# Will this change to a Trainium2 kernel pass its check?

The kernel runs 3 model parts in a row (tinystar, lstm, stablelm) on the 8 cores of one Trainium2 chip. It is written with Tile and Bass and kept as a source tree under src/, which a build step joins into one file. The check builds it, runs it in the instruction-level simulator with the race detector on, and compares the outputs with a reference. The source before the change passes.

## The change

~~~diff
--- a/src/common/stream.py
+++ b/src/common/stream.py
@@ -2,7 +2,7 @@
 from src.common.ring import SLOT, SLOTS
 from src.common.types import BF16
 SEMAPHORES = 12
-IN_FLIGHT = 3
+IN_FLIGHT = 2
 RUN = 1536
 class Load:
     def __init__(self, name, shape, parts, spot=None, at=0, run=RUN):
--- a/src/late.py
+++ b/src/late.py
@@ -2,7 +2,7 @@
 from src.tinystar import handover
 LATE = """
     d0 r0 d1 k2 w1  r1 p0 d2 k1  s r2 d3 b1 k1 b1  r3 o b4 d4 p2 b1  b4 r4 b4  b1 d5 b1 p3 b1  r5 d6 p4 y2-5
-    b4 r6 b5 d7 p5  r7 p6 v y5-7 c b1 p7 b1
+    b4 r6 b5 d7 p5  r7 p6 v y5-7 c v b1 p7 b1
 """
 def late_layers(core, lstm, keys, angles, y0, outs):
     attention = kept = None
~~~

## Review

The diff lowers IN_FLIGHT from 3 to 2 in src/common/stream.py and adds a "v" step to the second line of LATE in src/late.py. This look reads src/late.py from its first line to learn what the step "v" runs and which steps surround it. What does each letter of LATE call, and does a second "v" find work left?

~~~text
$ cat -n src/late.py | sed -n '1,70p'
1	from src.stablelm.layer import Attention
2	from src.tinystar import handover
3	LATE = """
4	    d0 r0 d1 k2 w1  r1 p0 d2 k1  s r2 d3 b1 k1 b1  r3 o b4 d4 p2 b1  b4 r4 b4  b1 d5 b1 p3 b1  r5 d6 p4 y2-5
5	    b4 r6 b5 d7 p5  r7 p6 v y5-7 c b1 p7 b1
6	"""
7	def late_layers(core, lstm, keys, angles, y0, outs):
8	    attention = kept = None
9	    for piece in LATE.split():
10	        kind, _, value = piece[0], None, piece[1:]
11	        if kind == "d":
12	            lstm.drive(int(value))
13	        elif kind == "r":
14	            lstm.step(int(value))
15	        elif kind == "p":
16	            lstm.project(int(value))
17	        elif kind == "s":
18	            lstm.share()
19	            attention = Attention(core, keys, angles, lstm.early, lambda: lstm.open(7, 8))
20	        elif kind == "k":
21	            keys.turn_groups(int(value), "SS" if attention else "VS")
22	        elif kind == "b":
23	            attention.emit(int(value))
24	        elif kind == "w":
25	            core.warm(int(value), "odd")
26	        elif kind == "o":
27	            kept = handover.send_output(core, y0)
28	        elif kind == "c":
29	            lstm.store_early(outs[1])
30	            handover.store_output(core, kept, outs[0])
31	        elif kind == "y":
32	            first, stop = value.split("-")
33	            lstm.send(int(first), int(stop))
34	        elif kind == "v":
35	            lstm.store(outs[1])
36	    attention.store(outs[2])
37	    lstm.store(outs[1])
~~~

Lines 34 to 37 show that "v" calls lstm.store(outs[1]), which line 37 calls again after the loop; the new "v" stands after "y5-7" and "c". Whether it finds work left was not shown by those lines. Following lstm.store, lstm.send and IN_FLIGHT from there: where are store, send, store_early and IN_FLIGHT defined and used in src?

~~~text
$ grep -rnE 'IN_FLIGHT|def store|def send|\.store\(|\.send\(|store_early|def share|SEMAPHORES|def emit|late_layers|def open' src
src/tinystar/handover.py:11:def open_handover(core):
src/tinystar/handover.py:17:def send_input(core, y0, exchange):
src/tinystar/handover.py:27:    marks = exchange.send(parts, "R p f -> S p R f")
src/tinystar/handover.py:29:def send_output(core, y0):
src/tinystar/handover.py:32:    ToFirst(core, [(rows[:, :], lambda rank: slots[rank])]).send([y0[:]])
src/tinystar/handover.py:34:def store_output(core, rows, out):
src/tinystar/project.py:29:    (mark,) = exchange.send([mine[:]], "R (j m) f -> S (R m) j f", sizes={"m": 16})
src/schedule.py:7:from src.late import late_layers
src/schedule.py:43:        late_layers(core, Lstm(core, loaded, xt), keys, angles, y0, outs)
src/common/stream.py:4:SEMAPHORES = 12
src/common/stream.py:5:IN_FLIGHT = 3
src/common/stream.py:16:        self.landed = [core.tc.alloc_semaphore(f"landed{i}") for i in range(SEMAPHORES)]
src/common/stream.py:18:    def open(self, name, mark):
src/common/stream.py:44:        landed = self.landed[self.count % SEMAPHORES]
src/common/stream.py:53:        if len(self.sections) > IN_FLIGHT:
src/common/stream.py:54:            earlier = self.sections[-1 - IN_FLIGHT].name
src/common/exchange.py:10:    def send(self, parts, pattern, sizes=None):
src/common/exchange.py:37:    def send(self, parts):
src/common/exchange.py:49:def store_on_first(core, engine, out, source):
src/lstm/step.py:51:    def share(self, mine):
src/lstm/step.py:52:        (mark,) = self.exchange.send([mine[:]], "R p f -> S p R f")
src/lstm/output.py:28:def share_rows(core, mine, fill):
src/lstm/output.py:33:    (mark,) = exchange.send([flat], "R (c j) f -> S (j c) R f", sizes={"c": 8})
src/lstm/output.py:36:def store_early_rows(core, rows, out):
src/lstm/layer.py:4:from src.lstm.output import EARLY, order_inputs, own_inputs, project_rows, rows_on_first, share_rows, store_early_rows
src/lstm/layer.py:29:    def share(self):
src/lstm/layer.py:31:    def open(self, first, stop):
src/lstm/layer.py:35:    def send(self, first, stop):
src/lstm/layer.py:37:        ToFirst(self.core, [slots]).send([part])
src/lstm/layer.py:38:    def store(self, out):
src/lstm/layer.py:42:    def store_early(self, out):
src/lstm/layer.py:43:        store_early_rows(self.core, self.early, out)
src/late.py:7:def late_layers(core, lstm, keys, angles, y0, outs):
src/late.py:29:            lstm.store_early(outs[1])
src/late.py:33:            lstm.send(int(first), int(stop))
src/late.py:35:            lstm.store(outs[1])
src/late.py:36:    attention.store(outs[2])
src/late.py:37:    lstm.store(outs[1])
src/stablelm/output.py:13:    def open(self):
src/stablelm/output.py:16:    def send(self, mix):
(46 lines in all)
~~~

The grep placed IN_FLIGHT at src/common/stream.py lines 5, 53 and 54, with SEMAPHORES at lines 4, 16 and 44, and Lstm.store at src/lstm/layer.py line 38. This look reads the stream class for the use of IN_FLIGHT. What do the sections, semaphores and ring slots guard, and which count depends on three sections being in flight?

~~~text
$ cat -n src/common/stream.py | sed -n '1,80p'
1	from src.common.order import SYNC
2	from src.common.ring import SLOT, SLOTS
3	from src.common.types import BF16
4	SEMAPHORES = 12
5	IN_FLIGHT = 3
6	RUN = 1536
7	class Load:
8	    def __init__(self, name, shape, parts, spot=None, at=0, run=RUN):
9	        self.name, self.shape, self.parts, self.spot, self.at, self.run = name, shape, parts, spot, at, run
10	class Gate:
11	    def __init__(self, name):
12	        self.name = name
13	class Stream:
14	    def __init__(self, core, items):
15	        self.core, self.items, self.next, self.slot, self.count = core, list(items), 0, 0, 0
16	        self.landed = [core.tc.alloc_semaphore(f"landed{i}") for i in range(SEMAPHORES)]
17	        self.tiles, self.marks, self.gate, self.sections = {}, {}, None, []
18	    def open(self, name, mark):
19	        self.marks[name] = mark
20	    def start(self, name):
21	        while name not in self.tiles:
22	            self._step()
23	    def run_ahead(self, count):
24	        for _ in range(count):
25	            if self.next == len(self.items) or (isinstance(self.items[self.next], Gate) and self.items[self.next].name not in self.marks):
26	                return
27	            self._step()
28	    def get(self, name, ahead=4):
29	        self.start(name)
30	        self.run_ahead(ahead)
31	        return self.tiles[name]
32	    def _step(self):
33	        item, core = self.items[self.next], self.core
34	        self.next += 1
35	        if isinstance(item, Gate):
36	            self.gate = self.marks[item.name]
37	            return
38	        if item.spot is None:
39	            spot, at = "ring", self.slot % SLOTS * SLOT
40	            self.slot += 1
41	        else:
42	            spot, at = item.spot, item.at
43	        tile = core.arena.tile(spot, item.shape, BF16, at=at, name=f"w_{item.name}")
44	        landed = self.landed[self.count % SEMAPHORES]
45	        self.count += 1
46	        done = {(landed, 16 * len(item.parts)): [tile[:]]}
47	        with core.tc.tile_critical(name=f"load_{item.name}", done=done) as section:
48	            for pick, source in item.parts:
49	                core.nc.sync.dma_start(out=pick(tile), in_=source, max_dma_last_dim=item.run).then_inc(landed, 16)
50	        if self.gate is not None:
51	            core.tc.add_manual_dep(section, self.gate.ins.name, SYNC, reason="bulk loads wait for the exchange")
52	        self.sections.append(section)
53	        if len(self.sections) > IN_FLIGHT:
54	            earlier = self.sections[-1 - IN_FLIGHT].name
55	            core.tc.add_manual_dep(section, earlier, SYNC, reason="an exchange queues behind all loads in flight")
56	        self.tiles[item.name] = tile
57	def whole(tile):
58	    return tile[:]
~~~

The earlier grep put Lstm.store at src/lstm/layer.py line 38, and whether a repeated "v" finds work left is still open. What does store write, does it change any state that the closing store on line 37 of src/late.py would need, and what do the sent slots hold?

~~~text
$ cat -n src/lstm/layer.py | sed -n '1,60p'
1	from src.common.exchange import ToFirst, store_on_first
2	from src.common.types import BF16, P
3	from src.lstm.config import SEQS, STEPS
4	from src.lstm.output import EARLY, order_inputs, own_inputs, project_rows, rows_on_first, share_rows, store_early_rows
5	from src.lstm.state import turn_state
6	from src.lstm.step import Gates, NextState
7	class Lstm:
8	    def __init__(self, core, loaded, xt):
9	        self.core, self.xt = core, xt
10	        state, self.cell = turn_state(core, *loaded)
11	        self.states = {0: state}
12	        stream = core.stream
13	        self.w_in, self.w_back, self.w_o = stream.get("w_in"), stream.get("w_back"), stream.get("lstm_o")
14	        self.x_mine, self.raws = own_inputs(core, xt)
15	        self.rows = core.arena.tile("y1_mine", [SEQS, STEPS, P], BF16, name="y1_mine")
16	        self.gates, self.early, self.sent = {}, None, []
17	    def drive(self, t):
18	        self.gates[t] = Gates(self.core, t)
19	        self.gates[t].drive(self.xt, self.w_in)
20	    def step(self, t):
21	        following = NextState(self.core, t)
22	        self.gates[t].recur(self.states[t], self.w_back)
23	        self.cell, mine = self.gates[t].close(self.cell)
24	        self.states[t + 1] = following.share(mine)
25	    def project(self, t):
26	        if t == 0:
27	            order_inputs(self.core, self.x_mine, self.raws)
28	        project_rows(self.core, t, self.x_mine, self.states[t + 1], self.w_o, self.rows[:, t, :])
29	    def share(self):
30	        self.early = share_rows(self.core, self.rows[:, 0:EARLY, :], lambda: self.project(EARLY - 1))
31	    def open(self, first, stop):
32	        rows, slots = rows_on_first(self.core, first, stop)
33	        self.sent.append((first, stop, rows))
34	        return slots, self.rows[:, first:stop, :]
35	    def send(self, first, stop):
36	        slots, part = self.open(first, stop)
37	        ToFirst(self.core, [slots]).send([part])
38	    def store(self, out):
39	        for first, stop, rows in self.sent:
40	            store_on_first(self.core, self.core.nc.sync, out[SEQS * first : SEQS * stop, :], rows[:, :])
41	        self.sent = []
42	    def store_early(self, out):
43	        store_early_rows(self.core, self.early, out)
~~~

Lines 38 to 41 of src/lstm/layer.py clear self.sent after a store, so a second "v" stores the slots opened since. IN_FLIGHT at stream.py lines 53 to 55 makes each load depend on the load two before, a stricter wait; lines 39 and 44 keep ring slots and 12 semaphores. Hazards: an early store of unready rows, a blocked sync queue, an outrun count. How do ToFirst and store_on_first wait?

~~~text
$ cat -n src/common/exchange.py | sed -n '1,70p'
1	from concourse import mybir
2	from concourse.libnrt import ArmIdentity, PhysicalAddress, logical_to_physical_core_id
3	from concourse.replica_groups import get_dma_mask_from_physical
4	from src.common.types import CORES, GROUP
5	class Gather:
6	    def __init__(self, core, outs, stream=None):
7	        self.outs, self.local_inc = outs, core.nc.gpsimd.remote_dma_broadcast_local_sem_inc
8	        self.manager = core.tc.collective(replica_groups=GROUP, shared_outs=outs, sems=2 * len(outs), stream=stream)
9	        self.collective = self.manager.__enter__()
10	    def send(self, parts, pattern, sizes=None):
11	        cc, sent = self.collective, []
12	        for recv, local, out, mine in zip(cc.sems[::2], cc.sems[1::2], self.outs, parts):
13	            form = dict(repeat=pattern, sizes=sizes, local_sem=local)
14	            sent.append((recv, cc.remote_dma_broadcast_einops(out, mine, remote_sem=recv, **form), out))
15	            cc.wait_inc(local, self.local_inc, acquire_for_writing=[mine])
16	        marks = [cc.wait_inc(recv, inc, acquire=[out]) for recv, inc, out in sent]
17	        self.manager.__exit__(None, None, None)
18	        return marks
19	def route_to_first(arm):
20	    rank = arm.logical % CORES
21	    phys = logical_to_physical_core_id(arm.logical - rank, arm.node_id_4)
22	    first = PhysicalAddress.from_phys(phys, arm.node_id_4)
23	    return rank, first.pnc, first.rid, get_dma_mask_from_physical(arm.pa.phys, first.phys)
24	def arriving_on_first():
25	    sums = {}
26	    for k in range(128):
27	        rank, _, _, mask = route_to_first(arm := ArmIdentity(k, n=128))
28	        sums.setdefault(arm.logical - rank, []).append(bin(mask).count("1"))
29	    (total,) = {sum(counts) for counts in sums.values()}
30	    return total
31	class ToFirst:
32	    def __init__(self, core, slots):
33	        self.core, self.slots, ties_none = core, slots, dict(stream="first", alternate_barrier_sems=True)
34	        outs = [out for out, _ in slots]
35	        self.manager = core.tc.collective(replica_groups=GROUP, shared_outs=outs, sems=2 * len(outs), **ties_none)
36	        self.collective = self.manager.__enter__()
37	    def send(self, parts):
38	        cc = self.collective
39	        for arm in self.core.tc.SwitchCoreId([mybir.EngineType.Pool], n=128):
40	            rank, pid, routing_id, mask = route_to_first(arm)
41	            route = dict(pid=pid, routing_id=routing_id, dma_engine_mask=mask)
42	            for (_, slot), mine, recv, sent in zip(self.slots, parts, cc.sems[::2], cc.sems[1::2]):
43	                cc.remote_dma(slot(rank), mine, remote_sem=recv, local_sem=sent, **route)
44	                cc.wait_inc(sent, bin(mask).count("1"), acquire_for_writing=[mine])
45	            if rank == 0:
46	                for (out, _), recv in zip(self.slots, cc.sems[::2]):
47	                    cc.wait_inc(recv, arriving_on_first(), acquire=[out])
48	        self.manager.__exit__(None, None, None)
49	def store_on_first(core, engine, out, source):
50	    engine.dma_start(out=out, in_=source, cond=core.pid < 1)
~~~

The stream class showed that a lower IN_FLIGHT changes the dependency on an earlier load and nothing about slots, and Lstm.open at layer.py line 31 appends (first, stop, rows) to self.sent. src/late.py line 19 hands a call of lstm.open(7, 8) to Attention. When does Attention call it, before or after the new "v"?

~~~text
$ cat -n src/stablelm/layer.py | sed -n '1,80p'
1	from src.common.types import BF16, P
2	from src.stablelm import mix as mixing
3	from src.stablelm import project, softmax
4	from src.stablelm.config import MINE
5	from src.stablelm.scores import scores
6	from src.stablelm.output import MixExchange, output, own_rows, store_output
7	from src.stablelm.weights import cast_angles
8	class Attention:
9	    def __init__(self, core, keys, angles, rows, open_last):
10	        self.core, self.rows = core, None
11	        self.pieces = task(self, core, keys, angles, rows, open_last)
12	    def emit(self, n=1):
13	        for _ in range(n):
14	            next(self.pieces)
15	    def store(self, out):
16	        store_output(self.core, self.rows, out)
17	def task(layer, core, keys, angles, rows, open_last):
18	    arena, nc = core.arena, core.nc
19	    angles = cast_angles(core, angles)
20	    x = project.take_rows(core, rows)
21	    xn = project.normed(core, x)
22	    yield
23	    h = project.turned(core, xn)
24	    yield
25	    bank = yield from project.queries_keys_values(core, h)
26	    qk = project.rotated(core, bank, angles)
27	    v_new = arena.tile("v_new", [P, MINE], BF16, name="v_new")
28	    nc.vector.tensor_copy(v_new[:], bank[:, 2, :])
29	    new = project.new_scores(core, qk)
30	    yield
31	    queries = project.turned_queries(core, qk)
32	    own = own_rows(core, x)
33	    yield
34	    s = yield from scores(core, keys, queries)
35	    weights = softmax.cleared_weights(core)
36	    top = softmax.tops(core, s)
37	    yield
38	    negative, wide = softmax.maxima(core, top, new)
39	    yield
40	    spread = softmax.spread_maxima(core, wide)
41	    softmax.cache_weights(core, s, spread, weights)
42	    diagonal = softmax.new_weights(core, new, negative)
43	    yield
44	    exchange = MixExchange(core)
45	    mix = yield from mixing.mixed(core, weights, diagonal, v_new, exchange.open)
46	    every = exchange.send(mix)
47	    yield
48	    layer.rows, send = output(core, own, every, open_last)
49	    yield
50	    send()
51	    yield
~~~

The grep listed open and send at src/stablelm/output.py lines 13 and 16, and the Attention object of src/late.py line 19 takes an opener for the last LSTM rows. Does the output stage send the LSTM rows of step 7 in one exchange with its own?

~~~text
$ cat -n src/stablelm/output.py | sed -n '1,60p'
1	from concourse import bass
2	from src.common.exchange import Gather, ToFirst, store_on_first
3	from src.common.matmul import accumulate
4	from src.common.types import ALU, BF16, F32, P
5	from src.stablelm.config import KT, MINE, SEQS
6	def own_rows(core, x):
7	    own = core.arena.tile("sx_mine", [P, MINE], BF16, name="sx_mine")
8	    core.nc.sync.dma_start(out=own[:], in_=x[:, bass.ds((core.pid % 4) * MINE, MINE)])
9	    return own
10	class MixExchange:
11	    def __init__(self, core):
12	        self.core = core
13	    def open(self):
14	        self.every = self.core.arena.tile("smix_all", [P, 8, 2, SEQS], BF16, name="smix_all")
15	        self.exchange = Gather(self.core, [self.every[:].rearrange("p r i b -> p r (i b)")], "rows")
16	    def send(self, mix):
17	        self.exchange.send([mix[:].rearrange("p i b -> p (i b)")], "R p f -> S p R f")
18	        return self.every
19	def output(core, own, every, open_last):
20	    arena, nc = core.arena, core.nc
21	    rows = arena.tile("y2", [P, 8, MINE], BF16, name="y2")
22	    other, part = open_last()
23	    last = ToFirst(core, [(rows[:], lambda rank: rows[:, rank, :]), other])
24	    core.warm(6, "odd")
25	    w = core.stream.get("so")
26	    bank = arena.bank("late", [P, MINE], F32, name="y2_bank")
27	    accumulate(nc, bank[:], [(every[:, k // 2, k % 2, :], w[:, k, :]) for k in range(KT)])
28	    mine = arena.tile("y2_mine", [P, MINE], BF16, name="y2_mine")
29	    nc.vector.tensor_tensor(mine[:], bank[:], own[:], ALU.add)
30	    return rows, lambda: last.send([mine[:], part])
31	def store_output(core, rows, out):
32	    store_on_first(core, core.nc.sync, out[:, :], rows[:].rearrange("b r f -> b (r f)"))
~~~

Lines 31 to 34 of src/lstm/layer.py take the receiving rows from rows_on_first, which layer.py imports from src/lstm/output.py. Whether two sets of rows share bytes is not yet shown. Where does rows_on_first place the rows of steps 2 to 5, 5 to 7 and 7 to 8, and on which engine does store_early_rows store?

~~~text
$ cat -n src/lstm/output.py | sed -n '1,70p'
1	from concourse import bass
2	from src.common.exchange import Gather
3	from src.common.types import BF16, F32, P
4	from src.lstm.config import KT, SEQS, STEPS
5	EARLY = 2
6	def own_inputs(core, xt):
7	    mine = core.arena.tile("x_mine", [P, STEPS, SEQS], BF16, name="x_mine")
8	    at, first, raws = 0, 0, []
9	    for part in xt:
10	        n = part.shape[-1] // 12
11	        raw = core.arena.tile("x_raw", [P, 8, 12 * n], BF16, at=at, name=f"x_raw{first}")
12	        core.nc.sync.dma_start(out=raw[:], in_=part[:, :, bass.ds(core.pid % 6, 1), :].squeeze(2))
13	        raws.append((raw, first, n))
14	        at, first = at + 192 * n, first + n
15	    return mine, raws
16	def order_inputs(core, mine, raws):
17	    for raw, first, n in raws:
18	        out = mine[:, first : first + n, :].rearrange("p t (c j) -> p t c j", c=8)
19	        core.nc.vector.tensor_copy(out, raw[:].rearrange("p c (t j) -> p t c j", j=12))
20	def project_rows(core, t, x_mine, state, w_o, out):
21	    nc = core.nc
22	    bank = core.arena.bank("rows", [SEQS, P], F32, name=f"y1_{t}_bank")
23	    nc.tensor.matmul(bank[:], x_mine[:, t, :], core.consts.eye[:], start=True, stop=False)
24	    nc.tensor.matmul(bank[:], core.consts.ones[0:1, 0:SEQS], core.rows_late.at("lstm_b_o", 0, P), start=False, stop=False)
25	    for k in range(KT):
26	        nc.tensor.matmul(bank[:], state[:, k, :], w_o[:, k, :], start=False, stop=k == KT - 1)
27	    nc.vector.tensor_copy(out, bank[:])
28	def share_rows(core, mine, fill):
29	    rows = core.arena.tile("y1", [SEQS, 8, EARLY, P], BF16, name="y1_early")
30	    exchange = Gather(core, [rows[:].rearrange("s r t u -> s r (t u)")], "rows")
31	    fill()
32	    flat = mine.rearrange("s t u -> s (t u)")
33	    (mark,) = exchange.send([flat], "R (c j) f -> S (j c) R f", sizes={"c": 8})
34	    core.stream.open("rows", mark)
35	    return rows
36	def store_early_rows(core, rows, out):
37	    for t in range(EARLY):
38	        step = out[SEQS * t : SEQS * (t + 1), :].rearrange("s (r u) -> s r u", u=P)
39	        core.nc.sync.dma_start(out=step, in_=rows[:, :, t, :])
40	def rows_on_first(core, first, stop):
41	    rows = core.nc.dram_tensor(f"y1_from{first}", [SEQS * (stop - first), 8 * P], BF16)
42	    slots = rows[:, :].rearrange("(t j c) (r u) -> r c j t u", j=12, c=8, u=P)
43	    return rows, (rows[:, :], lambda rank: slots[rank])
~~~

Lines 48 to 50 of stablelm/layer.py open the last rows in the next-to-last piece and send in the last; the new "v" precedes the last two "b1" steps, and exchange.py line 47 acquires rows on rank 0 before the store. The loads stay open: load N+12 reuses a semaphore. Where does Tile treat done semaphores and manual dependencies?

~~~text
$ grep -rnE 'def tile_critical|def add_manual_dep|alternate_barrier_sems|done: |done\.items|done=|def wait_inc|sem_clear|manual_dep' lib/concourse
(library or docs, not printed)
~~~

Stream._step at stream.py line 39 places loads without a spot at self.slot modulo SLOTS times SLOT, a name imported from src.common.ring, and whether fewer loads in flight alters any slot reuse is open. Which lines set SLOTS and SLOT, list the stream's loads and gates, and call stream.get, start or run_ahead?

~~~text
$ grep -rnE 'SLOTS|SLOT\b|Gate\(|Load\(|stream\.(get|start|run_ahead|open)|SYNC|add_manual_dep|self\.items' src
src/tinystar/handover.py:28:    core.stream.open("xt", marks[1])
src/tinystar/output.py:6:    w, nc = core.stream.get(f"o{i}"), core.nc
src/tinystar/layer.py:43:            core.stream.start("up01")
src/tinystar/project.py:21:    w = core.stream.get(f"kv{i}")
src/tinystar/project.py:30:    core.stream.open(f"kv{i}", mark)
src/tinystar/project.py:33:    w = core.stream.get(f"q{i}")
src/tinystar/weights.py:9:    kv = Load(f"kv{i}", [P, KT, 2 * HEAD], [
src/tinystar/weights.py:13:    q = Load(f"q{i}", [P, KT, WIDTH], [(whole, spread(w["q"]))])
src/tinystar/weights.py:14:    o = Load(f"o{i}", [P, KT, WIDTH], [(whole, w["o"].rearrange("(k p) n -> p k n", p=P))])
src/tinystar/weights.py:18:        ups.append(Load(f"up{i}{j}", [P, KT, WIDTH], [(whole, spread(w["up"][:, cut]))]))
src/tinystar/weights.py:19:        downs.append(Load(f"down{i}{j}", [P, KT, WIDTH], [(whole, spread(w["down"][cut, :]))]))
src/tinystar/ffn.py:37:    ups = [core.stream.get(f"up{i}{j}", ahead=0) for j in range(HIDDEN // WIDTH)]
src/tinystar/ffn.py:38:    downs = [core.stream.get(f"down{i}{j}", ahead=0) for j in range(HIDDEN // WIDTH)]
src/tinystar/ffn.py:39:    turned = [core.stream.get(f"keys{len(keys.tiles) + n}", ahead=0) for n in range(groups)]
src/tinystar/ffn.py:55:    core.stream.run_ahead(4)
src/schedule.py:22:        core.stream.start("q0")
src/common/stream.py:1:from src.common.order import SYNC
src/common/stream.py:2:from src.common.ring import SLOT, SLOTS
src/common/stream.py:15:        self.core, self.items, self.next, self.slot, self.count = core, list(items), 0, 0, 0
src/common/stream.py:25:            if self.next == len(self.items) or (isinstance(self.items[self.next], Gate) and self.items[self.next].name not in self.marks):
src/common/stream.py:33:        item, core = self.items[self.next], self.core
src/common/stream.py:39:            spot, at = "ring", self.slot % SLOTS * SLOT
src/common/stream.py:51:            core.tc.add_manual_dep(section, self.gate.ins.name, SYNC, reason="bulk loads wait for the exchange")
src/common/stream.py:55:            core.tc.add_manual_dep(section, earlier, SYNC, reason="an exchange queues behind all loads in flight")
src/common/order.py:2:SYNC = mybir.DependencyInfo(mybir.DependencyClass.Sync, mybir.DependencyReason.DATA)
src/common/order.py:3:NO_SYNC = mybir.DependencyInfo(mybir.DependencyClass.NoSync, mybir.DependencyReason.DATA)
src/common/order.py:5:    tc.add_manual_dep(later.ins, earlier.ins.name, SYNC, reason=reason)
src/common/order.py:7:    tc.add_manual_dep(later.ins, earlier.ins.name, NO_SYNC, reason=reason)
src/common/plan.py:1:from src.common.ring import SLOT, SLOTS
src/common/plan.py:27:KEYS = lay(RING, [("ring", SLOT * SLOTS)])
src/common/ring.py:1:SLOT = 9216
src/common/ring.py:2:SLOTS = 8
src/lstm/step.py:53:        self.core.stream.open(f"state{self.t}", mark)
src/lstm/output.py:34:    core.stream.open("rows", mark)
src/lstm/layer.py:13:        self.w_in, self.w_back, self.w_o = stream.get("w_in"), stream.get("w_back"), stream.get("lstm_o")
src/lstm/weights.py:12:        Load("w_in", [P, KT, 4, P], gate_blocks(ins["lstm_w_in"], pid), "ring", WEIGHTS["w_in"]),
src/lstm/weights.py:13:        Load("w_back", [P, KT, 4, P], gate_blocks(ins["lstm_w_back"], pid), "ring", WEIGHTS["w_back"]),
src/lstm/weights.py:14:        Load("lstm_o", [P, KT, P], [(whole, ins["lstm_w_o"][:, :].rearrange("(k p) n -> p k n", p=P))], "ring", WEIGHTS["lstm_o"]),
src/loads.py:15:        Gate("kv0"), o0, *up0[:2], *keys[0:2], *up0[2:], *down0[:2], kv1, *down0[2:], keys[2], q1, keys[3], o1, keys[4],
src/loads.py:16:        Gate("kv1"), up1[0], *keys[5:7], up1[1], *keys[7:9], *up1[2:], keys[9], *down1[:2], keys[10], down1[2], keys[11], down1[3],
(52 lines in all)
~~~

The library grep pointed to lib/concourse/tile_rust.pyi lines 675 and 849 for the manual dependency and tile_critical, and src/common/ring.py sets 8 slots of 9216 bytes, untouched by the diff. Stream.py line 44 still reuses a semaphore every 12 loads. What orders an increment of landed on its reuse, and does done wait or clear?

~~~text
$ cat -n lib/concourse/tile_rust.pyi | sed -n '847,925p'
(library or docs, not printed)
~~~

The grep listed the gates kv0 and kv1 at src/loads.py lines 15 and 16, and lines 33 and 34 of lstm/output.py open the mark named rows, but which loads follow late gates is not shown. Which loads stand behind the late gates, and where in the order is so?

~~~text
$ cat -n src/loads.py | sed -n '1,40p'
1	from src.common.stream import Gate
2	from src.lstm import weights as lstm
3	from src.stablelm import cache
4	from src.stablelm import weights as stablelm
5	from src.tinystar import weights as tinystar
6	def bulk(core, ins):
7	    keys = [cache.key_load(ins, g) for g in range(16)]
8	    values = [cache.value_load(ins, g) for g in range(16)]
9	    w_in, w_back, lstm_o = lstm.loads(ins, core.pid)
10	    sq, sk, sv, so = stablelm.loads(ins)
11	    kv0, q0, o0, up0, down0 = tinystar.loads(ins, 0)
12	    kv1, q1, o1, up1, down1 = tinystar.loads(ins, 1)
13	    return [
14	        kv0, q0,
15	        Gate("kv0"), o0, *up0[:2], *keys[0:2], *up0[2:], *down0[:2], kv1, *down0[2:], keys[2], q1, keys[3], o1, keys[4],
16	        Gate("kv1"), up1[0], *keys[5:7], up1[1], *keys[7:9], *up1[2:], keys[9], *down1[:2], keys[10], down1[2], keys[11], down1[3],
17	        w_in, w_back, lstm_o, *keys[12:14],
18	        Gate("xt"), *keys[14:],
19	        Gate("state0"), sq,
20	        Gate("rows"), sk, sv, *values[0:2],
21	        Gate("state3"), *values[2:], so,
22	    ]
~~~

src/loads.py lines 19 to 22 put the late loads behind state0, rows and state3, with so last; its queue place against the new store was not shown. The stub at tile_rust.pyi lines 849 to 855 gave only a signature, so how done waits or clears stays open. Stream lines 44 and 53 to 55 link load N+12 to N through steps of two. Does the changed kernel pass?

## Verdict

1. The change makes each stream load depend on the load two before it instead of three (stream.py 53-55), and adds a store of the LSTM rows before the last two attention pieces.
2. Semaphore reuse: load N+12 takes the semaphore of load N (stream.py 4, 44). Four steps of three linked them before; six steps of two link them now, since 12 is a multiple of both. Likely no semaphore race, though the code behind done was not read.
3. Memory: ring places follow self.slot (stream.py 39), which the diff does not alter; ring.py keeps 8 slots of 9216 bytes.
4. Unready rows: Lstm.store empties self.sent (layer.py 38-41). The new "v" follows y5-7, so it finds (5, 7). Rows (7, 8) are appended only when output calls open_last (stablelm/output.py 22), in the next-to-last piece (stablelm/layer.py 48-51), after the new "v". The closing store at late.py 37 takes them.
5. Arrival: exchange.py 47 acquires the rows on rank 0 before the conditional DMA of line 50. rows_on_first makes a separate DRAM tensor per first step, so no bytes are shared.
6. Blocking weighs most: the store may hold the sync queue, and so is last in loads.py 21. y5-7 precedes that output in program order, and the added load dependency points backwards, so a cycle is unlikely. The scheduler's final order and the alternating barrier sets were not read and stay open.

Forecast: passes.

## The check

~~~text
tile_stack_tinystar_lstm_stablelm.py: 44 modules, 1488 lines
Relative error of output 0 in the simulator: 4.516e-03
Relative error of output 1 in the simulator: 4.788e-03
Relative error of output 2 in the simulator: 5.883e-03
1 passed
~~~

## What the pass rests on

The check passed, with relative errors of 4.516e-03, 4.788e-03 and 5.883e-03; the code behind done stayed unread. Stream reuses each landed semaphore after 12 loads. The earlier library grep named tile_critical in tile_rust.pyi only as a stub. Which pages in docs describe done and the reuse of its semaphore?

~~~text
$ grep -rnE 'tile_critical.*done|done=|`done`|done semaphore|done'"'"'s' docs
(library or docs, not printed)
~~~

The stub in tile_rust.pyi at lines 849 to 855 carried no body, so the rule for reusing a done semaphore is open from the library side as well. The store added by "v" rests on exchange.py line 47. Does tile_rust.pyi hold messages or comments on a section's done semaphore and its reuse?

~~~text
$ grep -rnE 'done=|done semaphore|tile_critical\(' lib/concourse/tile_rust.pyi
(library or docs, not printed)
~~~

The docs grep pointed to docs/trainium-docs/programming-models/02-tile.md, lines 135 to 160, where values of a done semaphore count from the section's entry and sections can share one; the Python stub added nothing more. Does Tile make a later section wait for the earlier one before it increments a shared semaphore, or does that order stay with the kernel?

~~~text
$ cat -n docs/trainium-docs/programming-models/02-tile.md | sed -n '133,172p'
(library or docs, not printed)
~~~

Line 157 of 02-tile.md says that an increment of a semaphore listed in done= is held until the count of the previous section is complete; increments from other cores are excepted. The landed semaphores are listed at stream.py line 46 and incremented by this core's own loads, so Tile orders their reuse. Safety therefore rests on the place of "v" against open_last in stablelm/output.py line 22. What does lib/concourse/tile.py say of touching shared_outs of an open collective before the arrival is acquired?

~~~text
$ grep -rnE 'shared_outs|ready signal|before the (first )?wait|acquire=' lib/concourse/tile.py
(library or docs, not printed)
~~~

The grep in lib/concourse/tile.py printed single lines, among them 629 in the docstring of TileCollectiveContext: that a collective's data is ready has to be declared through acquire= or acquire_for_writing=, and the token does not stand in for them. No line that was printed refuses a local read of a shared output between ready signal and arrival. The place of "v" before the next-to-last "b1" is therefore tested. Does a store of rows (7, 8) between open_last and send fail, and under which name?

The added store is safe because "v" stands before the "b1" piece in which output calls open_last (stablelm/output.py line 22), so self.sent holds only rows (5, 7), whose arrival exchange.py line 47 acquires. With "v" after that piece, self.sent also holds (7, 8), whose collective is open and whose transfers come only in the last piece. The store on sync then reads y1_from7 with no acquire from exchange.py line 47 ahead of it. It should read DRAM that no core has written, likely stopping on an uninitialized read.

~~~diff
--- a/src/late.py
+++ b/src/late.py
@@ -2,7 +2,7 @@
 from src.tinystar import handover
 LATE = """
     d0 r0 d1 k2 w1  r1 p0 d2 k1  s r2 d3 b1 k1 b1  r3 o b4 d4 p2 b1  b4 r4 b4  b1 d5 b1 p3 b1  r5 d6 p4 y2-5
-    b4 r6 b5 d7 p5  r7 p6 v y5-7 c v b1 p7 b1
+    b4 r6 b5 d7 p5  r7 p6 v y5-7 c b1 v p7 b1
 """
 def late_layers(core, lstm, keys, angles, y0, outs):
     attention = kept = None
~~~

The build likely accepts the kernel, and worker 1, the core 0 that stores, should stop with a bad read: uninitialized bytes of y1_from7 at the DMA of exchange.py line 50.

~~~text
tile_stack_tinystar_lstm_stablelm.py: 44 modules, 1488 lines
E   concourse.bass_interp.WorkerRaceCondition: Worker process crashed during simulation: 1 (exit code 1)
E   Worker 1 raised bass_rust.RaceCondition: Multi-core race on y1_from7: prior op issued by core 0, current op issued by core 0 (detected on core 0)
E   READ(y1_from7) without proper synchronization with prior op WRITE(y1_from7) that updates collective_4_88 to 80, but this READ only waited on collective_4_88 >= 64. The current op is SDMA packets on HWDGE queue of SP (qSPDynamicHW) engines 0,1,2,3,4,5,6,7,8,9,10,11,12,13,14,15 (#81 on engine 0).
E   Prior Instruction I-4834 :  PL RemoteDMAHostgenTriggerAnt wait:S[DVE_88]>=229 out=[dt.bfloat16@y1_from7_set:[[1024, 8], [8192, 12], [1, 128]]] in=[dt.bfloat16@y1_mine_2159_set+896:[[1024, 96], [1, 128]]] local_sem_update=SyncUpdate(sync_type='semaphore', id=121, ant_name='collective_5_88', update_mode='sem-add-imm', update_value=16, update_reg=None) dma_engine_masks=[65535] alu_ops=[0] n_srcs=[1] n_dsts=[1] dst_core_ids=[4] dst_routing_ids=[0] dst_write_sems=[120] dst_write_sem_names=['collective_4_88'] src_core_ids=[256] src_read_sems=[256] src_read_sem_names=['']  layer=timed_kernel
E   Current Instruction I-4802 :  SP DMACopy wait:S[DMAHW7_88]>=32 out=[dt.bfloat16@out_1_set:R[SP_tmp_10040][[6144, 16], [1, 6144]], R64[SP_bcreg1_lo:SP_bcreg1_hi]] in=[dt.bfloat16@y1_from7_set:[[6144, 16], [1, 6144]], R64[SP_bcreg1_lo:SP_bcreg1_hi]] queue=qSPDynamicHW mode=Copy oob_is_err=False cce_op=AluOpType.bypass single_packet=False ant_dge_precooked=False  update:S[DMAHW7_88]+=16 layer=timed_kernel
E   Prior WRITE AP: PhysicalAccessPattern(ap=[[1024, 8], [8192, 12], [1, 128]], offset=0, dtype=dt.bfloat16, dynamic_ap_info=None, memref='y1_from7', memsetref='y1_from7_set', shape_register=None, bass_ap=None)
E   Current READ AP: PhysicalAccessPattern(ap=[[6144, 16], [1, 6144]], offset=0, dtype=dt.bfloat16, dynamic_ap_info=None, memref='y1_from7', memsetref='y1_from7_set', shape_register=None, bass_ap=None)
E   Shadow view of prior WRITE:2407
E   Shadow view of current READ:2409
E   Prior Instruction Traceback:
E     File "test_sim_stack_tinystar_lstm_stablelm.py", line 1161, in test_tile_stack_tinystar_lstm_stablelm
E       _rtest()
E     File "test_sim_stack_tinystar_lstm_stablelm.py", line 867, in test_tile_stack_tinystar_lstm_stablelm
E       _ret = tile_stack_tinystar_lstm_stablelm_kernel(tc, ins, outs)
E     File "src/main.py:19, in tile_stack_tinystar_lstm_stablelm_kernel
E       schedule__run(tc, ins, outs)
E     File "src/schedule.py:43, in schedule__run
E       late__late_layers(core, lstm_layer__Lstm(core, loaded, xt), keys, angles, y0, outs)
E     File "src/late.py:23, in late__late_layers
E       attention.emit(int(value))
E     File "src/stablelm/layer.py:14, in emit
E       next(self.pieces)
E     File "src/stablelm/layer.py:50, in stablelm_layer__task
E       send()
E     File "src/stablelm/output.py:30, in <lambda>
E       return rows, lambda: last.send([mine[:], part])
E     File "src/common/exchange.py:43, in send
E       cc.remote_dma(slot(rank), mine, remote_sem=recv, local_sem=sent, **route)
E     File "concourse/tile.py", line 1128, in remote_dma
E   Current Instruction Traceback:
E     File "test_sim_stack_tinystar_lstm_stablelm.py", line 1161, in test_tile_stack_tinystar_lstm_stablelm
E       _rtest()
E     File "test_sim_stack_tinystar_lstm_stablelm.py", line 867, in test_tile_stack_tinystar_lstm_stablelm
E       _ret = tile_stack_tinystar_lstm_stablelm_kernel(tc, ins, outs)
E     File "src/main.py:19, in tile_stack_tinystar_lstm_stablelm_kernel
E       schedule__run(tc, ins, outs)
E     File "src/schedule.py:43, in schedule__run
E       late__late_layers(core, lstm_layer__Lstm(core, loaded, xt), keys, angles, y0, outs)
E     File "src/late.py:35, in late__late_layers
...
E       common_exchange__store_on_first(self.core, self.core.nc.sync, out[lstm_config__SEQS * first : lstm_config__SEQS * stop, :], rows[:, :])
E     File "src/common/exchange.py:50, in common_exchange__store_on_first
E       engine.dma_start(out=out, in_=source, cond=core.pid < 1)
E   caused by RuntimeError: in instruction I-4802: OpDebugInfo(OpDebugInfoData { op_name: None, tensorizer_id: None, filename: Some("tile_stack_tinystar_lstm_stablelm.py"), lineno: Some(593), bass_funcname: Some("common_exchange__store_on_first"), kernel_name: Some("test_tile_stack_tinystar_lstm_stablelm:timed_kernel"), 
1 failed
~~~

## Why

In src/late.py the added "v" follows y5-7 and precedes the piece in which output calls open_last, so Lstm.store finds only rows (5, 7), already sent through ToFirst and acquired on rank 0. The closing store takes rows (7, 8). Moving only "v" behind that piece made worker 1 raise RaceCondition on y1_from7: the read on the sync queue had waited only for collective_4_88 >= 64, while the remote write brings it to 80. The runs do not isolate IN_FLIGHT = 2; the passing run only includes it.

The forecast of the try slipped in expecting an uninitialized read: the race detector named core 0's own remote write as the prior operation.

Lstm.store placed after the send of every row set in self.sent held, and placed between open_last and the send of rows (7, 8) it raced.

Read before the verdict: src/late.py:1-70, src/common/stream.py:1-80, src/lstm/layer.py:1-60, src/common/exchange.py:1-70, src/stablelm/layer.py:1-80, src/stablelm/output.py:1-60, src/lstm/output.py:1-70, lib/concourse/tile_rust.pyi:847-925, src/loads.py:1-40.
